# Will this change to a Trainium2 kernel pass its check?

The kernel runs 3 model parts in a row (olmo, olmoed, whisper) on the 8 cores of one Trainium2 chip. It is written with Tile and Bass and kept as a source tree under src/, which a build step joins into one file. The check builds it, runs it in the instruction-level simulator with the race detector on, and compares the outputs with a reference. The source before the change passes.

## The change

~~~diff
--- a/src/olmo/stages.py
+++ b/src/olmo/stages.py
@@ -53,7 +53,7 @@
         query_or_key(k, k.bank(b, [P, CW], F32, f"k{i}"), "k", i)
     project(k, k.vps[0], "w_v", 0, range(0, 4))
     sent = send_statistics(k, 6)
-    k.stream(k.gu_loads[:5], behind=sent, depth=DEPTH)
+    k.stream(k.gu_loads[:4], behind=sent, depth=DEPTH)
     project(k, k.vps[0], "w_v", 0, range(4, KT))
     k.nc.scalar.copy(k.v[0][:], k.vps[0][:])
 def attention(k):
@@ -102,7 +102,7 @@
     o_project(k, 0, (4, 5))
     keep_warm(k, 3, 6)
     o_project(k, 1, (4, 5))
-    k.stream(k.gu_loads[5:] + k.down_loads, behind=k.ex.gate("y0"), depth=DEPTH)
+    k.stream(k.gu_loads[4:] + k.down_loads, behind=k.ex.gate("y0"), depth=DEPTH)
     x_part(k, 1, (6, 7, 4, 5))
     keep_warm_in(k, 14, k.x2ps[1, 0][:])
 def hidden(k):
--- a/src/olmoed/loads.py
+++ b/src/olmoed/loads.py
@@ -38,7 +38,7 @@
         n = 4 if x < XT - 1 else 2
         for i in range(0, 4, n):
             t = k.tile(f"wd{x}_{i}", [128, n, DT], area=area, at=at + i)
-            loads.append(Load((t, src[:, i : i + n]), piece=2048))
+            loads.append(Load((t, src[:, i : i + n])))
             for j in range(n):
                 k.wd[x, i + j] = t[:, j]
     return loads
--- a/src/olmoed/stages.py
+++ b/src/olmoed/stages.py
@@ -58,5 +58,4 @@
     gate_up_half(k, 1, wait=WAIT_UP)
     hidden(k)
     exchange_hidden(k)
-    keep_warm(k, 46, "warm")
 
--- a/src/schedule.py
+++ b/src/schedule.py
@@ -1,6 +1,7 @@
 from src.common.handover import add_halves, store, store_slots, sums_to_all, sums_to_rank0
 from src.common.isa import P
 from src.common.order import follow
+from src.common.products import keep_warm
 from src.olmo import plan as olmo_plan
 from src.olmo import stages as olmo_stages
 from src.olmo.config import D
@@ -29,12 +30,12 @@
         olmo_stages.output_projection(olmo)
         olmoed_constants(olmoed)
         heads = olmoed_loads.attention_loads(olmoed)
-        olmoed.stream([olmoed_loads.small_load(olmoed), *heads[:4]])
+        olmoed.stream([olmoed_loads.small_load(olmoed), *heads[:5]])
         olmo_stages.hidden(olmo)
         sent = olmo_stages.first_sums(olmo)
-        olmoed.stream(heads[4:5], behind=sent)
+        olmoed.stream(heads[5:6], behind=sent)
         sent = olmo_stages.first_rows(olmo, olmoed.x)
-        olmoed.stream(heads[5:] + olmoed_loads.expert_loads(olmoed), behind=sent)
+        olmoed.stream(heads[6:] + olmoed_loads.expert_loads(olmoed), behind=sent)
         olmoed_plan.receive(olmoed, olmo)
         olmoed_stages.prepare(olmoed)
         olmoed_stages.attention(olmoed)
@@ -52,6 +53,7 @@
     return sums
 def run_olmoed(olmo, olmoed, whisper, sums):
     overflow(olmoed)
+    keep_warm(olmoed, 40, "warm")
     with olmoed.ex.phase(olmoed_plan.SUMS, sums):
         vector_tiles(whisper)
         whisper.stream(whisper_loads.first_loads(whisper))
--- a/src/whisper/cross_kv.py
+++ b/src/whisper/cross_kv.py
@@ -7,8 +7,8 @@
 class CrossKV:
     def __init__(self, k):
         self.k, self.fill, self.n, self.keys_done, self.tiles = k, k.fill, 0, False, 0
-        self.memT = k.tile("memT", [128, KT, KEYS], area="later")
-        self.KTp = k.tile("KTp", [128, 3, KEYS], area="later")
+        self.memT = k.tile("memT", [128, KT, KEYS], area="later", at=44)
+        self.KTp = k.tile("KTp", [128, 3, KEYS], area="later", at=59)
         k.nc.gpsimd.memset(self.KTp[0:64, 2, :], 0.0)
         unit = {"T": self.mem_tiles, "K": self.keys, "H": self.last_head_keys, "V": self.values}
         for what in PLAN["kv_order"].split():
--- a/src/whisper/loads.py
+++ b/src/whisper/loads.py
@@ -16,22 +16,19 @@
     return [(t, out, src[lo:hi, :, :]) for out, lo, hi in cuts]
 def first_loads(k):
     k.maps("mem_raw")
-    return [Load(*gb_parts(k, "a"), *row_parts(k, "b_k", "b_v", "b_q", "b_o"))]
+    small = Load(*gb_parts(k, "a"), *row_parts(k, "b_k", "b_v", "b_q", "b_o"))
+    piece = PLAN["piece"]
+    return [small, audio(k, (0, 1), piece), audio(k, (2, 3), piece), weight(k, "w_ck", piece), audio(k, (4, 5), piece)]
 def input_loads(k):
     return [
         weight(k, "w_k"),
         weight(k, "w_v"),
         weight(k, "w_q"),
         Load(*gb_parts(k, "cm"), *row_parts(k, "b_cq", "b_co", "b_down"), *vbias_parts(k)),
-        weight(k, "w_ck"),
-        audio(k, (0,)),
-        audio(k, (1,)),
-        audio(k, (2,)),
         Load(*out_parts(k, "w_o")),
-        audio(k, (3, 4), piece=PLAN["piece"]),
     ]
 def query_loads(k):
-    return [audio(k, (5,), piece=PLAN["piece"]), weight(k, "w_cq", piece=PLAN["piece"])]
+    return [weight(k, "w_cq", piece=PLAN["piece"])]
 def value_loads(k):
     t, src = k.tile("w_up", [128, KT, HID], area="later"), by_partition(k.ins["w_up"])
     up = [(t, t[:, i:i + 2, :], src[:, i:i + 2, :]) for i in range(0, KT, 2)]
--- a/src/whisper/plan.py
+++ b/src/whisper/plan.py
@@ -29,8 +29,8 @@
     sets=("mix", "x1", "maxima", "outputs", "mixA", "mixB", "x2", "down0", "down1", "rows"),
 )
 PLAN = {
-    "warm0": 33, "warm_a": 3, "qkvw": 4, "e3w": 14, "e4w": 17, "e5w": 2, "ln_m": 4,
-    "e1": 10, "e2": 21, "ln_c": 3, "cq": 2, "per_pair": 2,
+    "warm0": 6, "warm_a": 3, "qkvw": 4, "e3w": 14, "e4w": 17, "e5w": 2, "ln_m": 4,
+    "e0": 22, "e1": 4, "e2": 6, "ln_c": 3, "cq": 2, "per_pair": 2,
     "rescale_at": 5,
     "piece": 1280,
     "kv_order": "T00 T01 T10 T11 T20 T21 K00 T30 K01 T31 K02 K03 T40 K04 T41 K05 K06 T50 K07 T51 K08 K09 "
--- a/src/whisper/stages.py
+++ b/src/whisper/stages.py
@@ -27,13 +27,14 @@
 def start(k):
     k.fill = Fill()
     k.gb_a = gain_bias_evac(k, "a", gain_bias_rows(k, "a", "k0"))[0]
+    k.kv = CrossKV(k)
+    k.fill.emit(PLAN["e0"])
     keep_warm(k, PLAN["warm0"], "S1")
 def first_norm(k):
     hT = ln_input(k)
     copy_x_own(k)
     return hT
 def self_attention_half(k, hT):
-    k.kv = CrossKV(k)
     keep_warm(k, PLAN["warm_a"], "S1")
     qkv = project_qkv(k, hT)
     keep_warm(k, PLAN["qkvw"], "S1", 256)
~~~

## Review

The diff moves the construction of CrossKV into start in src/whisper/stages.py, with a fill.emit of 22 units, and pins memT at 44 and KTp at 59. This read of src/whisper/cross_kv.py asks what the units read and write, and which tiles and banks they take.

~~~text
$ cat -n src/whisper/cross_kv.py | sed -n '1,80p'
1	from src.common.isa import AF, BF
2	from src.common.order import apart
3	from src.common.products import contract, copies, transposes
4	from src.whisper.config import GH, KEYS, KT
5	from src.whisper.plan import PLAN
6	from src.whisper.vectors import vbias_columns
7	class CrossKV:
8	    def __init__(self, k):
9	        self.k, self.fill, self.n, self.keys_done, self.tiles = k, k.fill, 0, False, 0
10	        self.memT = k.tile("memT", [128, KT, KEYS], area="later")
11	        self.KTp = k.tile("KTp", [128, 3, KEYS], area="later")
12	        k.nc.gpsimd.memset(self.KTp[0:64, 2, :], 0.0)
13	        unit = {"T": self.mem_tiles, "K": self.keys, "H": self.last_head_keys, "V": self.values}
14	        for what in PLAN["kv_order"].split():
15	            self.fill.add(unit[what[0]], int(what[1]), int(what[2:] or 0))
16	    def need_keys(self):
17	        while not self.keys_done:
18	            self.fill.emit(1)
19	        self.fill.flush()
20	    def need_values(self, t):
21	        while self.tiles <= t:
22	            self.fill.emit(1)
23	        if self.tiles == t + 1:
24	            self.fill.flush()
25	    def frames(self, half):
26	        return slice(384 * half, 384 * half + 384)
27	    def mem_tiles(self, t, half):
28	        k = self.k
29	        at = f"k{(2 * t + half) % 3}" if t < 3 else f"S{t % 2}{'ab'[half]}"
30	        ps = k.bank(at, [128, 5, 128], BF, "memT_ps")
31	        transposes(k, ps, [k.mem_raw[t][:, 5 * half + i::KT] for i in range(5)])
32	        self.fill.flush()
33	        [copy] = copies(k, "DA"[half])
34	        self.fill.later(copy, self.memT[:, 5 * half:5 * half + 5, 128 * t:128 * t + 128], ps[:])
35	    def keys(self, half, i):
36	        k, nc, frames = self.k, self.k.nc, self.frames(half)
37	        if i == 0:
38	            self.fill.flush()
39	            self.kp = [k.bank((("k0", "k1"), ("k2", "t0"))[half][p], name="k_ps") for p in range(2)]
40	        for p, ps in enumerate(self.kp):
41	            weight = k.w_ck[:, i, 128 * p:128 * p + 128]
42	            nc.tensor.matmul(ps[:, 0:384], weight, self.memT[:, i, frames], start=(i == 0), stop=(i == KT - 1))
43	        if i == KT - 1:
44	            if half == 0:
45	                vbias_columns(k, "t0")
46	            for p, ps in enumerate(self.kp):
47	                self.fill.later(nc.scalar.activation, self.KTp[:, p, frames], ps[:, 0:384], AF.Identity, bias=k.vb[:, p:p + 1])
48	    def last_head_keys(self, first, _):
49	        k, nc = self.k, self.k.nc
50	        if first == 0:
51	            self.k4 = k.bank("k0", name="k4_ps")
52	        for i in (first, first + 1):
53	            for half in range(2):
54	                out, frames = self.k4[64 * half:64 * half + 64, 0:384], self.memT[:, i, self.frames(half)]
55	                nc.tensor.matmul(out, k.w_ck[:, i, 256:320], frames, start=(i == 0), stop=(i == KT - 1))
56	        if first == KT - 2:
57	            self.keys_done = True
58	            for half in range(2):
59	                rows = slice(64 * half, 64 * half + 64)
60	                dst = self.KTp[64:128, 2, self.frames(half)]
61	                self.fill.later(nc.scalar.activation, dst, self.k4[rows, 0:384], AF.Identity, bias=k.vb[rows, 2:3])
62	    def values(self, t, part):
63	        k = self.k
64	        if part == 0:
65	            self.fill.flush()
66	            self.n += 1
67	            self.vp = k.bank(f"k{self.n % 2}", name="v_ps")
68	        ps, steps = self.vp, range(5 * part, 5 * part + 5)
69	        contract(k, ps[:, 0:320], lambda i: self.memT[:, i, 128 * t:128 * t + 128], lambda i: k.w_cv[:, i, :], steps, part == 0, part == 1)
70	        if part == 1:
71	            self.tiles += 1
72	            [copy] = copies(k, PLAN["v_evac"][t])
73	            self.fill.later(self.store_values, copy, t, ps)
74	    def store_values(self, copy, t, ps):
75	        evac = copy(self.k.Vaug[:, t, :, 0:64], ps[:, 0:320].rearrange("p (h d) -> p h d", h=GH))
76	        apart(self.k, evac, self.k.ones_fill[t], "values and ones are alternating columns, which Tile takes as one span")
~~~

Units T take banks k0 to k2 for t below 3, else S0 or S1 halves; lines 47 to 61 defer copies, and line 47 needs k.vb from vbias_columns on t0. From PLAN in the diff, this look asks for the order, the areas, the banks and the sets in src/whisper/plan.py.

~~~text
$ cat -n src/whisper/plan.py | sed -n '1,60p'
1	from src.common.arena import Span
2	from src.common.exchange import Phase
3	from src.common.isa import F32
4	from src.whisper.config import COLS, GH, HALF, PAD, T
5	AREAS = {
6	    "early": Span("mid", 0, 64),
7	    "later": Span("low"),
8	    "act": Span("turn", 12),
9	    "act_m": Span("turn", 0, 8),
10	    "x": Span("turn", 8, 4),
11	    "const": Span("rest", 4, 4),
12	    "act_c": Span("rest", 8, 14),
13	    "recv": Span("rest", 23.75),
14	}
15	EARLY = ("w_k", "w_v", "w_q", "w_ck", "w_cq", "w_o")
16	BANK = {"k0": 0, "k1": 1, "k2": 2, "t0": 3, "S0": 4, "S0a": 4, "S0b": 5, "S1": 6, "S1a": 6, "S1b": 7}
17	PHASE = Phase(
18	    "recv",
19	    {
20	        **{name: ([128, n * (8 * HALF + PAD)],) for name, n in (("recs_f", 3), ("recmA", 1), ("recmB", 2))},
21	        "rec1": ([T, 8, 86], F32),
22	        "mrec": ([T, GH], F32),
23	        "orec": ([128, GH, HALF],),
24	        "rec2": ([T, 8, 86], F32),
25	        "recd0": ([T, 8, COLS // 2],),
26	        "recd1": ([T, 8, COLS // 2],),
27	        "recf": ([T, 8, COLS],),
28	    },
29	    sets=("mix", "x1", "maxima", "outputs", "mixA", "mixB", "x2", "down0", "down1", "rows"),
30	)
31	PLAN = {
32	    "warm0": 33, "warm_a": 3, "qkvw": 4, "e3w": 14, "e4w": 17, "e5w": 2, "ln_m": 4,
33	    "e1": 10, "e2": 21, "ln_c": 3, "cq": 2, "per_pair": 2,
34	    "rescale_at": 5,
35	    "piece": 1280,
36	    "kv_order": "T00 T01 T10 T11 T20 T21 K00 T30 K01 T31 K02 K03 T40 K04 T41 K05 K06 T50 K07 T51 K08 K09 "
37	                "K10 K11 K12 K13 K14 K15 K16 K17 K18 K19 H0 H2 H4 H6 H8 "
38	                "V00 V01 V10 V11 V20 V21 V30 V31 V40 V41 V50 V51",
39	    "v_evac": "AAADDD",
40	}
~~~

The lines of CrossKV did not show where start stands among the stages. From the hunk in src/whisper/stages.py, this look asks which banks, emits and warm products stand in start, first_norm and the later stages, and in what order.

~~~text
$ cat -n src/whisper/stages.py | sed -n '1,80p'
1	from src.common.order import Fill
2	from src.common.place import Side
3	from src.common.products import keep_warm
4	from src.whisper.config import HALF, T
5	from src.whisper.cross_attn import cross_attention, cross_maxima, cross_output, cross_queries
6	from src.whisper.cross_kv import CrossKV
7	from src.whisper.layernorm import ln_gathered, ln_input
8	from src.whisper.loads import down_loads, query_loads, value_loads
9	from src.whisper.masks import build_perm, copy_x_own, finish_masks
10	from src.whisper.mlp import mlp
11	from src.whisper.plan import PHASE, PLAN
12	from src.whisper.self_attn import project_qkv, self_attention, self_output
13	from src.whisper.vectors import gain_bias_evac, gain_bias_rows
14	def receive_buffers(k):
15	    shared = PHASE.tiles(k)
16	    for t, n in ((k.recs_f, 3), (k.recmA, 1), (k.recmB, 2)):
17	        k.nc.gpsimd.memset(t[:, 8 * n * HALF:], 0.0)
18	    k.recs = k.recs_f[:, 0:24 * HALF].rearrange("p (r c) -> p r c", r=8)
19	    k.recd = (k.recd0[:], k.recd1[:])
20	    k.nc.gpsimd.memset(k.recf[:, 1:], 0.0)
21	    return shared
22	def prepare(k):
23	    k.maps("gates")
24	    k.side = Side(k, "const")
25	    build_perm(k)
26	    finish_masks(k)
27	def start(k):
28	    k.fill = Fill()
29	    k.gb_a = gain_bias_evac(k, "a", gain_bias_rows(k, "a", "k0"))[0]
30	    keep_warm(k, PLAN["warm0"], "S1")
31	def first_norm(k):
32	    hT = ln_input(k)
33	    copy_x_own(k)
34	    return hT
35	def self_attention_half(k, hT):
36	    k.kv = CrossKV(k)
37	    keep_warm(k, PLAN["warm_a"], "S1")
38	    qkv = project_qkv(k, hT)
39	    keep_warm(k, PLAN["qkvw"], "S1", 256)
40	    self_attention(k, *qkv)
41	    k.stream(query_loads(k), behind=k.gates["mix"])
42	    k.fill.emit(PLAN["e1"])
43	    self_output(k)
44	    k.fill.emit(PLAN["e2"])
45	def cross_attention_half(k):
46	    hT = ln_gathered(k, k.rec1, k.gb_c, k.perm[:], "c")
47	    k.stream(value_loads(k), behind=k.gates["ln_c"])
48	    cross_queries(k, hT)
49	    diag = cross_maxima(k)
50	    k.stream(down_loads(k), behind=k.gates["maxima"])
51	    cross_attention(k, diag)
52	    cross_output(k)
53	def last_norm(k):
54	    k.hT_m = ln_gathered(k, k.rec2, k.gb_m, k.c.ident[0:T, 0:T], "m")
55	def last_product(k):
56	    mlp(k, k.hT_m)
~~~

The lines of CrossKV did not show when mem_raw and w_ck are loaded. From the hunk in src/schedule.py, this look asks what precedes whisper's start: which kernels, phases, streams and areas are open there.

~~~text
$ cat -n src/schedule.py | sed -n '1,80p'
1	from src.common.handover import add_halves, store, store_slots, sums_to_all, sums_to_rank0
2	from src.common.isa import P
3	from src.common.order import follow
4	from src.olmo import plan as olmo_plan
5	from src.olmo import stages as olmo_stages
6	from src.olmo.config import D
7	from src.olmoed import loads as olmoed_loads
8	from src.olmoed import plan as olmoed_plan
9	from src.olmoed import stages as olmoed_stages
10	from src.olmoed.constants import constants as olmoed_constants
11	from src.olmoed.down import down
12	from src.olmoed.overflow import overflow
13	from src.whisper import loads as whisper_loads
14	from src.whisper import plan as whisper_plan
15	from src.whisper import stages as whisper_stages
16	from src.whisper.config import T as TEXT
17	from src.whisper.masks import fills_on_pool, masks_on_pool
18	from src.whisper.vectors import vector_tiles
19	def run(olmo, olmoed, whisper):
20	    olmoed.tile("x", [P, D], area="x")
21	    sums = run_olmo(olmo, olmoed, whisper)
22	    run_olmoed(olmo, olmoed, whisper, sums)
23	    run_whisper(olmo, olmoed, whisper)
24	def run_olmo(olmo, olmoed, whisper):
25	    with olmo.ex.phase(olmo_plan.PHASE, [*olmo_plan.PHASE.tiles(olmo), olmoed.x]):
26	        olmo_stages.start(olmo)
27	        olmo_stages.queries_keys_values(olmo)
28	        olmo_stages.attention(olmo)
29	        olmo_stages.output_projection(olmo)
30	        olmoed_constants(olmoed)
31	        heads = olmoed_loads.attention_loads(olmoed)
32	        olmoed.stream([olmoed_loads.small_load(olmoed), *heads[:4]])
33	        olmo_stages.hidden(olmo)
34	        sent = olmo_stages.first_sums(olmo)
35	        olmoed.stream(heads[4:5], behind=sent)
36	        sent = olmo_stages.first_rows(olmo, olmoed.x)
37	        olmoed.stream(heads[5:] + olmoed_loads.expert_loads(olmoed), behind=sent)
38	        olmoed_plan.receive(olmoed, olmo)
39	        olmoed_stages.prepare(olmoed)
40	        olmoed_stages.attention(olmoed)
41	        olmoed_stages.partial_rows(olmoed)
42	        olmoed_stages.routing(olmoed)
43	        olmoed.stream(olmoed_loads.late_expert_loads(olmoed))
44	        olmoed_stages.finished_rows(olmoed)
45	        olmo_stages.last_rows(olmo)
46	        olmoed.stream(olmoed_loads.down_loads(olmoed, range(5)))
47	        masks_on_pool(whisper)
48	        sums = olmoed_plan.SUMS.tiles(olmoed)
49	        olmoed.nc.gpsimd.memset(olmoed.halves[TEXT:, 1:], 0.0)
50	        olmoed_stages.experts(olmoed)
51	        whisper_stages.prepare(whisper)
52	    return sums
53	def run_olmoed(olmo, olmoed, whisper, sums):
54	    overflow(olmoed)
55	    with olmoed.ex.phase(olmoed_plan.SUMS, sums):
56	        vector_tiles(whisper)
57	        whisper.stream(whisper_loads.first_loads(whisper))
58	        down(olmoed)
59	        sums_to_all(olmoed, olmoed.y, olmoed.halves, TEXT)
60	        fills_on_pool(whisper)
61	        sent = olmoed.ex.let_go(olmoed.y[0:1, 0:1])
62	        whisper.stream(whisper_loads.input_loads(whisper), behind=sent)
63	        whisper_stages.start(whisper)
64	        whisper.tile("x", [P, D], area="x")
65	        add_halves(olmoed, olmoed.halves, whisper.x, range(3), slice(0, TEXT))
66	        sums_to_rank0(olmoed, olmoed.y, olmoed.halves, TEXT)
67	def run_whisper(olmo, olmoed, whisper):
68	    with whisper.ex.phase(whisper_plan.PHASE, whisper_stages.receive_buffers(whisper)):
69	        hT = whisper_stages.first_norm(whisper)
70	        add_halves(olmoed, olmoed.halves, whisper.x, (3,), slice(0, TEXT))
71	        add_halves(olmoed, olmoed.halves, whisper.x, range(4), slice(TEXT, P))
72	        whisper_stages.self_attention_half(whisper, hT)
73	        whisper_stages.cross_attention_half(whisper)
74	        whisper_stages.last_norm(whisper)
75	        stores = [
76	            store(olmo, olmo.out[0:P, :], olmoed.x[:], whisper.nc.sync),
77	            store_slots(olmo, olmo.out[P:, :], olmo.out_all, whisper.nc.sync),
78	            store(olmoed, olmoed.out[:, :], whisper.x[:], whisper.nc.sync),
79	        ]
80	        follow(whisper.tc, stores[0].ins, whisper.gates["ln_m"], "stores behind an exchange")
~~~

PLAN's first 22 units end with K09, whose evacuations are only queued by lines 46 and 47 of cross_kv.py; S1 also serves T3x and T5x. This look asks how Fill in src/common/order.py runs queued copies and whether emit flushes at its end.

~~~text
$ cat -n src/common/order.py | sed -n '1,60p'
1	from concourse import mybir
2	class Pipeline:
3	    def __init__(self, k, name, *hops):
4	        self.sems = {h: k.tc.alloc_semaphore(f"{name}_{h}") for h in hops}
5	        self.count, self.done = dict.fromkeys(hops, 0), {}
6	        self.section = k.tc.tile_critical(name=name, done=self.done)
7	    def __enter__(self):
8	        self.section.__enter__()
9	        return self
10	    def __exit__(self, *error):
11	        for hop, n in self.count.items():
12	            self.done.setdefault((self.sems[hop], n), [])
13	        return self.section.__exit__(*error)
14	    def signal(self, hop, instruction, tiles=()):
15	        instruction.then_inc(self.sems[hop], 1)
16	        self.count[hop] += 1
17	        if tiles:
18	            self.done[self.sems[hop], self.count[hop]] = list(tiles)
19	    def wait(self, engine, hop, count=None):
20	        engine.wait_ge(self.sems[hop], self.count[hop] if count is None else count)
21	class Fill:
22	    def __init__(self):
23	        self.units, self.late = [], []
24	    def add(self, fn, *args):
25	        self.units.append((fn, args))
26	    def emit(self, n):
27	        for _ in range(min(n, len(self.units))):
28	            fn, args = self.units.pop(0)
29	            fn(*args)
30	    def drain(self):
31	        self.emit(len(self.units))
32	        self.flush()
33	    def later(self, fn, *args, **how):
34	        self.late.append((fn, args, how))
35	    def flush(self):
36	        while self.late:
37	            fn, args, how = self.late.pop(0)
38	            fn(*args, **how)
39	def follow(tc, later, earlier, why):
40	    sync = mybir.DependencyInfo(mybir.DependencyClass.Sync, mybir.DependencyReason.DATA)
41	    tc.add_manual_dep(later, earlier.ins.name, sync, reason=why)
42	def apart(k, a, b, why):
43	    k.tc.declare_no_dep(a.ins, b.ins, reason=why)
~~~

The plan puts w_ck in area early at mid 0 to 64, and schedule.py calls first_norm, which calls ln_input, at line 69, after start at line 63. This look asks where whisper calls bank, flush, emit and later, to see which bank is taken between K09 and the flush of its two copies.

~~~text
$ grep -rnE '\.bank\(|def bank|fill\.(emit|flush|later)|area="later"|mem_raw' src
src/olmoed/down.py:7:    ps_y = [k.bank(f"sums{n}", [T, HALF], name="ps_y") for n in range(2)]
src/olmoed/overflow.py:23:    ps = k.bank("sums0", [T, DT], name="ps_y")
src/whisper/cross_attn.py:12:    qps = k.bank("S0a", name="q_ps")
src/whisper/cross_attn.py:20:    k.fill.emit(PLAN["cq"])
src/whisper/cross_attn.py:30:        S = {s: k.bank(f"S{s}", [128, 2, 512], name="sc_ps") for s in heads}
src/whisper/cross_attn.py:38:        k.fill.emit(PLAN["per_pair"])
src/whisper/cross_attn.py:52:    ps = k.bank("t0", name="a_ps")
src/whisper/cross_attn.py:60:    ol = k.bank("k2", name="ol_ps")
src/whisper/cross_attn.py:63:        st = k.bank(("S0a", "S0b", "S1a", "S1b")[t % 4], name="st_ps")
src/whisper/cross_attn.py:76:        k.fill.emit(1)
src/whisper/cross_attn.py:109:    yps = k.bank("t0", name="y2_ps")
src/whisper/stages.py:42:    k.fill.emit(PLAN["e1"])
src/whisper/stages.py:44:    k.fill.emit(PLAN["e2"])
src/whisper/cross_kv.py:10:        self.memT = k.tile("memT", [128, KT, KEYS], area="later")
src/whisper/cross_kv.py:11:        self.KTp = k.tile("KTp", [128, 3, KEYS], area="later")
src/whisper/cross_kv.py:18:            self.fill.emit(1)
src/whisper/cross_kv.py:19:        self.fill.flush()
src/whisper/cross_kv.py:22:            self.fill.emit(1)
src/whisper/cross_kv.py:24:            self.fill.flush()
src/whisper/cross_kv.py:30:        ps = k.bank(at, [128, 5, 128], BF, "memT_ps")
src/whisper/cross_kv.py:31:        transposes(k, ps, [k.mem_raw[t][:, 5 * half + i::KT] for i in range(5)])
src/whisper/cross_kv.py:32:        self.fill.flush()
src/whisper/cross_kv.py:34:        self.fill.later(copy, self.memT[:, 5 * half:5 * half + 5, 128 * t:128 * t + 128], ps[:])
src/whisper/cross_kv.py:38:            self.fill.flush()
src/whisper/cross_kv.py:39:            self.kp = [k.bank((("k0", "k1"), ("k2", "t0"))[half][p], name="k_ps") for p in range(2)]
src/whisper/cross_kv.py:47:                self.fill.later(nc.scalar.activation, self.KTp[:, p, frames], ps[:, 0:384], AF.Identity, bias=k.vb[:, p:p + 1])
src/whisper/cross_kv.py:51:            self.k4 = k.bank("k0", name="k4_ps")
src/whisper/cross_kv.py:61:                self.fill.later(nc.scalar.activation, dst, self.k4[rows, 0:384], AF.Identity, bias=k.vb[rows, 2:3])
src/whisper/cross_kv.py:65:            self.fill.flush()
src/whisper/cross_kv.py:67:            self.vp = k.bank(f"k{self.n % 2}", name="v_ps")
src/whisper/cross_kv.py:73:            self.fill.later(self.store_values, copy, t, ps)
src/whisper/masks.py:20:    k.tile("Vaug", [128, NKT, GH, 128], area="later")
src/whisper/mlp.py:11:    ps = k.bank("t0", name="sum_ps")
src/whisper/mlp.py:19:    U = [k.bank(at, name="up_ps") for at in ("k0", "k1", "k2", "t0")]
src/whisper/mlp.py:35:        sums = [k.bank(b, [128, 4, COLS // 2], name="dn_ps") for b in at]
src/whisper/vectors.py:28:    ps = k.bank(at, [128, KT, n], BF, "gbT_" + t)
src/whisper/vectors.py:36:    ps = k.bank(at, [128, 20], BF, "vbT")
src/whisper/self_attn.py:10:    k_ps, v_ps = k.bank("S0a", name="k_s_ps"), k.bank("S0b", name="v_s_ps")
src/whisper/self_attn.py:12:    q_ps = k.bank("t0", name="q_s_ps")
src/whisper/self_attn.py:39:    s_ps, t_ps = k.bank("S1a", name="sa_ps"), k.bank("S1b", name="st_s_ps")
(79 lines in all)
~~~

From first_norm in src/whisper/stages.py, which calls ln_input imported from src/whisper/layernorm.py, this look asks which banks that norm takes and whether it flushes or emits units of the fill before it takes them.

~~~text
$ cat -n src/whisper/layernorm.py | sed -n '1,60p'
1	from src.common.isa import AF, ALU, BF, F32
2	from src.common.norms import inv_rms
3	from src.common.products import keep_warm, transposes
4	from src.whisper.config import COLS, D, EPS, KT, PAD, T
5	from src.whisper.plan import PLAN
6	EVAC = (("D", (0, 1, 2)), ("A", (3, 4)), ("D", (5, 6, 7)), ("A", (8, 9)))
7	READY = (0, 3, 1, 4, 2, 5, 8, 6, 9, 7)
8	def rstd_of(k, mv, tag):
9	    rstd = k.tile("rstd_" + tag, [T, 1], F32, "const")
10	    inv_rms(k, rstd[:], mv[:, 1:2], EPS)
11	    return rstd
12	def transpose_h(k, h, gb, perm, tag):
13	    nc, (gain, bias) = k.nc, gb
14	    flat = k.tile("hT_" + tag, [128, KT * T + PAD], area="act_m" if tag == "m" else "act")
15	    nc.gpsimd.memset(flat[:, KT * T:], 0.0)
16	    hT = flat[:, 0:KT * T].rearrange("p (k t) -> p k t", k=KT)
17	    views = []
18	    for (_, ks), at in zip(EVAC, ("S0a", "S1a", "S0b", "S1b")):
19	        ps = k.bank(at, [128, len(ks), T], BF, f"tr_{tag}{at}")
20	        views.append(ps)
21	        transposes(k, ps, [h[:, i::KT] for i in ks], perm)
22	    if tag == "c":
23	        k.fill.emit(PLAN["ln_c"])
24	    if tag == "m":
25	        keep_warm(k, PLAN["ln_m"], "t0")
26	    for (eng, ks), ps in zip(EVAC, views):
27	        for n, i in enumerate(ks):
28	            if eng == "D":
29	                nc.vector.tensor_scalar(hT[:, i, :], ps[:, n, :], gain[:, i:i + 1], bias[:, i:i + 1], ALU.mult, ALU.add)
30	            else:
31	                nc.scalar.activation(hT[:, i, :], ps[:, n, :], AF.Identity, bias=bias[:, i:i + 1], scale=gain[:, i:i + 1])
32	    return flat, hT
33	def ln_input(k):
34	    v, x = k.nc.vector, k.x[0:T, 0:D]
35	    st, mv = k.tile("st_a", [T, 4, 6], F32, "const"), k.tile("mv_a", [T, 2], F32, "const")
36	    for i in range(4):
37	        v.bn_stats(st[:, i, :], x[:, 320 * i:320 * (i + 1)])
38	    v.bn_aggr(mv[:], st[:])
39	    rstd = rstd_of(k, mv, "a")
40	    h = k.tile("h_a", [T, D], area="act")
41	    v.tensor_scalar(h[:], x, mv[:, 0:1], rstd[:], ALU.subtract, ALU.mult)
42	    return transpose_h(k, h, k.gb_a, k.perm[:], "a")
43	def residual_payload(k, ps, tag):
44	    pay = k.tile("pay_" + tag, [T, 86], F32, "act_m")
45	    pb = pay[:].bitcast(BF)[:, 0:COLS]
46	    k.nc.vector.tensor_copy(pb, ps)
47	    k.nc.vector.bn_stats(pay[:, 80:86], pb)
48	    return pay
49	def split_residual(k, x, tag):
50	    xb, rest = k.tile("xb_" + tag, [T, COLS], area="act_m"), k.tile("xr_" + tag, [T, COLS], F32, "act_m")
51	    k.nc.gpsimd.tensor_copy(xb[:], x[:])
52	    k.nc.gpsimd.tensor_tensor(rest[:], x[:], xb[:], ALU.subtract)
53	    return xb, rest
54	def ln_gathered(k, rec, gb, perm, tag):
55	    v = k.nc.vector
56	    mv = k.tile("mv_" + tag, [T, 2], F32, "const")
57	    k.gates["ln_" + tag] = v.bn_aggr(mv[:], rec[:, :, 80:86])
58	    rstd = rstd_of(k, mv, tag)
59	    x = rec[:].bitcast(BF)[:, :, 0:COLS]
60	    h = k.tile("h_" + tag, [T, D], area="act_m" if tag == "m" else "act")
~~~

The transposes of ln_input take S1b at layernorm.py lines 18 to 21, while the T51 copy that reads S1b is queued, since emit does not flush. Where is the bank helper defined, and where is a tile released or placed?

~~~text
$ grep -rnE 'def (bank|tile|stream|keep_warm|maps|place|copies|transposes)|release|psum|bank|offset=|at=' src/common
src/common/products.py:6:def copies(k, letters):
src/common/products.py:9:def column_blocks(k, out, width, letters, bank, product):
src/common/products.py:11:        ps, cols = bank(n), slice(width * n, width * (n + 1))
src/common/products.py:15:def transposes(k, ps, blocks, ident=None):
src/common/products.py:29:def keep_warm(k, n, bank, cols=512):
src/common/products.py:31:        ps = k.bank(bank, [P, 512], F32, "warm")
src/common/products.py:34:def keep_warm_in(k, n, ps):
src/common/handover.py:3:    k.ex.swap(x[:], rows, "x", repeat="R (t b) c -> S (R t) (b c)", sizes={"b": 8})
src/common/handover.py:5:    k.ex.swap(halves[0:rows], y[0:rows], "y", repeat="R p f -> S p R f")
src/common/arena.py:26:    def tile(self, name, shape, dtype=BF, at=None):
src/common/arena.py:38:        return self.pool.tile(shape, dtype, name=name, tag=f"{name}_{offset}", offset=offset)
src/common/arena.py:42:        self.psum = stack.enter_context(tc.tile_pool(name="banks", bufs=1, space=PSUM))
src/common/arena.py:46:    def bank(self, i, shape, dtype=F32, name="ps"):
src/common/arena.py:47:        return self.psum.tile(shape, dtype, name=f"{name}_b{i}", tag=f"{name}_b{i}", offset=BANK_BYTES * i)
src/common/arena.py:51:    def tile(self, at, shape, dtype=F32, name="ps"):
src/common/arena.py:52:        return self.arena.bank(self.names.get(at, at), shape, dtype, name)
src/common/arena.py:54:        return self.arena.bank(next(self.turn), shape, dtype)
src/common/stream.py:9:    def tiles(self):
src/common/rope.py:5:def angle_load(k, area, tiles, at=None):
src/common/rope.py:6:    rows = k.tile("angle_rows", [16, 2, tiles, 8, HALF], area=area, at=at)
src/common/exchange.py:13:    def tiles(self, k):
src/common/program.py:13:    def __init__(self, program, name, out, areas, banks=None, turn=()):
src/common/program.py:18:        self.banks = Banks(program.arena, banks or {}, turn)
src/common/program.py:20:    def tile(self, name, shape, dtype=BF, area="small", at=None):
src/common/program.py:25:    def tiles(self, name, n, shape, dtype=BF, area="small"):
src/common/program.py:29:    def maps(self, *names):
src/common/program.py:32:    def bank(self, at, shape=(128, 512), dtype=F32, name="ps"):
src/common/program.py:33:        return self.banks.tile(at, list(shape), dtype, name)
src/common/program.py:35:        return self.banks.next(shape, dtype)
src/common/norms.py:11:    k.ex.swap(every, row, name, repeat=GATHER_ROWS)
~~~

The diff pins memT at 44 and KTp at 59 in area later. What do lib sources say on a tile used after its slot or address goes to another tile: error, release or wait?

~~~text
$ grep -rnE '(after|been|was|already|is) (it was )?(released|overwritten|stale)|use.after.(free|release)|[Dd]eadlock|stale|overlapping tile' lib/concourse
(library or docs, not printed)
~~~

The tile calls of src/common/arena.py lines 38 and 47 pass an offset with a pool tag that carries the name. This look asks which docs state what a later tile at the same offset waits for.

~~~text
$ grep -rnE 'offset=|same offset|overlap|[Rr]elease|last (use|access|read)|[Dd]eadlock' docs
(library or docs, not printed)
~~~

The grep of src/common printed the tile calls of src/common/arena.py without the code around them. This look asks how the arena places at= and sequential offsets, so that memT at 44 and KTp at 59 of area later can be weighed, and how banks are taken.

~~~text
$ cat -n src/common/arena.py | sed -n '1,56p'
1	from itertools import combinations, cycle
2	from typing import NamedTuple
3	from concourse import mybir
4	from src.common.isa import BF, F32, PSUM
5	KIB = 1024
6	ZONES = {"low": (0, 64), "mid": (64, 32), "high": (96, 32), "turn": (128, 32), "const": (160, 8), "rest": (168, 39.75)}
7	BANK_BYTES = 2048
8	class Span(NamedTuple):
9	    zone: str
10	    lo: float = 0
11	    size: float | None = None
12	    over: tuple = ()
13	    def range(self):
14	        start, whole = ZONES[self.zone]
15	        first = int((start + self.lo) * KIB)
16	        return first, first + int((whole - self.lo if self.size is None else self.size) * KIB)
17	def check_areas(layer, spans):
18	    for m, n in combinations(spans, 2):
19	        (a, b), (c, d) = spans[m].range(), spans[n].range()
20	        assert b <= c or d <= a or m in spans[n].over or n in spans[m].over, f"{layer}: areas {m} and {n} share bytes"
21	class Area:
22	    def __init__(self, pool, name, span):
23	        self.pool, self.name, self.places = pool, name, {}
24	        self.lo, self.hi = span.range()
25	        self.next = self.lo
26	    def tile(self, name, shape, dtype=BF, at=None):
27	        size = mybir.dt.size(dtype)
28	        for n in shape[1:]:
29	            size *= n
30	        size = -(-size // 32) * 32
31	        if at is not None:
32	            offset = self.lo + int(at * KIB)
33	        else:
34	            offset, room = self.places.setdefault(name, (self.next, size))
35	            assert size <= room, f"{name}: the first tile of this name was smaller"
36	            self.next = max(self.next, offset + room)
37	        assert self.lo <= offset and offset + size <= self.hi, f"{name}: area {self.name} is {offset + size - self.hi} bytes too small"
38	        return self.pool.tile(shape, dtype, name=name, tag=f"{name}_{offset}", offset=offset)
39	class Arena:
40	    def __init__(self, tc, stack):
41	        self.sbuf = stack.enter_context(tc.tile_pool(name="arena", bufs=1))
42	        self.psum = stack.enter_context(tc.tile_pool(name="banks", bufs=1, space=PSUM))
43	    def areas(self, layer, spans):
44	        check_areas(layer, spans)
45	        return {name: Area(self.sbuf, f"{layer}.{name}", span) for name, span in spans.items()}
46	    def bank(self, i, shape, dtype=F32, name="ps"):
47	        return self.psum.tile(shape, dtype, name=f"{name}_b{i}", tag=f"{name}_b{i}", offset=BANK_BYTES * i)
48	class Banks:
49	    def __init__(self, arena, names, turn):
50	        self.arena, self.names, self.turn = arena, names, cycle(turn)
51	    def tile(self, at, shape, dtype=F32, name="ps"):
52	        return self.arena.bank(self.names.get(at, at), shape, dtype, name)
53	    def next(self, shape, dtype=F32):
54	        return self.arena.bank(next(self.turn), shape, dtype)
~~~

Arena line 47 gives one fixed bank per index, and the docs search pointed to the section on tile offsets in docs/trainium-docs/programming-models/02-tile.md, linked at line 29. What does that page say of a taken slot and waits?

~~~text
$ grep -rnE '[Oo]ffset|displac|last (use|access|read)|[Dd]eadlock|stale|evict|slot|old tile|earlier tile' docs/trainium-docs/programming-models/02-tile.md
(library or docs, not printed)
~~~

The page states that the first write of a tile at an offset waits for the last use of earlier tiles on those bytes, and that, where manual_schedule fixes an engine's order, compilation ends in a deadlock when the slot one instruction waits for is freed solely by an instruction written after it on that engine. It does not show which scheduling mode the kernel uses. Does the check report such a cycle on S1b?

## Verdict

1. The change emits 22 units in start, before ln_input. Counting kv_order at src/whisper/plan.py lines 36 and 37, the last four are K07, T51, K08 and K09.
2. T51 takes S1b (cross_kv.py line 29), bank 7 (plan.py line 16). Its copy, letter A, is only queued (line 34). Fill.emit does not flush (order.py lines 26 to 30), and K08 and K09 do not flush; K10 does (line 38).
3. Before, CrossKV was built after ln_input, so no queued copy crossed that norm. Now transpose_h takes S1b for tr_a (layernorm.py lines 18 to 21) while the T51 copy is unissued. keep_warm on S1 takes bank 6, whose T50 copy T51 flushed.
4. The Tile page says that a first write at an offset waits for the last use of earlier tiles there. The T51 copy comes with K10 in the e1 emit, after ln_input, project_qkv and self_attention. The scalar activations on S1b (layernorm.py line 31) stand ahead of it and need the transposes, which wait for the copy: a cycle. The scheduling mode was not read, so the refusal is likely.
5. memT at 44 and KTp at 59 end at 59 and 63.5 KiB, inside the 64 of low; neighbours in later were not all read, open. The changed load streams, removed piece and moved warm products are open and weigh less; k0 and k1 hold K sums, with no bank call for them seen in ln_input.

Forecast: deadlock.

## The check

~~~text
tile_stack_olmo_olmoed_whisper.py: 49 modules, 2282 lines
E   concourse.bass_interp.DeadlockException: Deadlock detected!
E   Tile tr_aS1b_b7_3511 (needed by I-3512, InstMatmult from src/common/products.py:17) is waiting for a slot of tag 'tr_aS1b_b7' (without tag= or offset=, a tile's tag is its name) of pool 'banks' (bufs=1); live tiles on the bytes of that tag's free slots: memT_ps_b7_3312.
E   If tiles on the same bytes must be live at the same time, give one of them other bytes, for example with offset= or a larger ring window.
Core 0 deadlocked waiting for tile slot tr_aS1b_b7_3511 (space=PSUM, bytes=262144, tag=Some("tr_aS1b_b7_banks_98")) in I-3512
(cores stuck: [0]; every core's waits and its program are in check.log)
1 failed
~~~

## Finding the cause

The check reports the cycle: tr_aS1b_b7_3511 waits for memT_ps_b7_3312. A flush in start would also issue K09's two activations, which read k.vb (cross_kv.py line 47). This look asks what vbias_columns in src/whisper/vectors.py needs.

~~~text
$ cat -n src/whisper/vectors.py | sed -n '1,50p'
1	from src.common.isa import BF, F32
2	from src.common.products import row_on_all, transposes
3	from src.common.stream import as_row
4	from src.whisper.config import COLS, D, KT
5	ROWS = {"b_k": 320, "b_q": 320, "b_v": 320, "b_o": COLS, "b_co": COLS, "b_down": COLS, "b_cq": 320}
6	def vector_tiles(k):
7	    k.gb_rows = {t: k.tile("gb_" + t, [2 * len(t), D], area="early") for t in ("a", "cm")}
8	    k.row = {n: k.tile("row_" + n, [1, w], area="early") for n, w in ROWS.items()}
9	    k.nc.vector.memset(k.tile("vbias", [20, 128], area="early")[:], 0.0)
10	def gb_parts(k, t):
11	    names = [p + c for c in t for p in ("g_", "b_")]
12	    return [(k.gb_rows[t], k.gb_rows[t][i:i + 1, :], as_row(k.ins[n])) for i, n in enumerate(names)]
13	def row_parts(k, *names):
14	    return [(k.row[n], as_row(k.ins[n])) for n in names]
15	def vbias_parts(k):
16	    t, ck = k.vbias, k.ins["b_ck"]
17	    parts = [(t, t[0:2, :], ck[0:256].rearrange("(k p) -> k p", p=128))]
18	    for half in range(2):
19	        parts.append((t, t[2:3, 64 * half:64 * half + 64], ck[256:320].rearrange("(o n) -> o n", o=1)))
20	    parts.append((t, t[3:8, :], k.ins["b_up"][:].rearrange("(k p) -> k p", p=128)))
21	    src = k.ins["b_cv"][:].rearrange("(g c) -> g c", g=4)
22	    for b in range(3):
23	        w = 128 if b < 2 else 64
24	        parts.append((t, t[8 + 4 * b:12 + 4 * b, 0:w], src[:, 128 * b:128 * b + w]))
25	    return parts
26	def gain_bias_rows(k, t, at):
27	    n = 2 * len(t)
28	    ps = k.bank(at, [128, KT, n], BF, "gbT_" + t)
29	    transposes(k, ps, [k.gb_rows[t][:, i::KT] for i in range(KT)], k.c.ident[0:n, 0:n])
30	    return ps
31	def gain_bias_evac(k, t, ps):
32	    gb = k.tile("gbf_" + t, [128, 2 * len(t), KT], F32, "const")
33	    k.nc.vector.tensor_copy(gb[:], ps[:].rearrange("p k i -> p i k"))
34	    return [(gb[:, 2 * i, :], gb[:, 2 * i + 1, :]) for i in range(len(t))]
35	def vbias_columns(k, at):
36	    ps = k.bank(at, [128, 20], BF, "vbT")
37	    k.nc.tensor.transpose(ps[:], k.vbias[:], k.c.ident[0:20, 0:20])
38	    k.nc.vector.tensor_copy(k.tile("vb", [128, 8], F32, "const")[:], ps[:, 0:8])
39	    k.nc.vector.tensor_copy(k.tile("bcv", [128, 12], area="const")[:], ps[:, 8:20])
40	def open_with_bias(k, ps, name):
41	    row_on_all(k, ps, k.row[name][:, 0:ps.free_size()], stop=False)
~~~

The check's message gave one waiting slot, and the manual scheduling mode is unknown. This look asks what check.log lists of memT_ps_b7_3312, its users and other live tiles or waits around it.

~~~text
$ grep -rnE 'memT_ps_b|tr_aS1b|waiting for|k_ps_b' check.log
2:Core 0, ins I-3513, InstMatmult from src/common/products.py:17 deadlocked waiting for instruction I-3512, InstMatmult from src/common/products.py:17 to start in instruction I-3513
3:Core 0, ins I-3522, InstActivation from src/whisper/layernorm.py:31 deadlocked waiting for instruction I-3512, InstMatmult from src/common/products.py:17 to complete in instruction I-3522
4:Core 0, ins I-3522, InstActivation from src/whisper/layernorm.py:31 deadlocked waiting for instruction I-3513, InstMatmult from src/common/products.py:17 to complete in instruction I-3522
5:Core 0, ins I-3523, InstActivation from src/whisper/layernorm.py:31 deadlocked waiting for instruction I-3513, InstMatmult from src/common/products.py:17 to complete in instruction I-3523
6:Core 0, ins I-3523, InstActivation from src/whisper/layernorm.py:31 deadlocked waiting for instruction I-3522, InstActivation from src/whisper/layernorm.py:31 to start in instruction I-3523
7:Core 0, ins I-3525, InstTensorCopy from src/whisper/masks.py:31 deadlocked waiting for instruction I-3523, InstActivation from src/whisper/layernorm.py:31 to start in instruction I-3525
8:Core 0, ins I-3532, InstMatmult from src/common/products.py:33 deadlocked waiting for instruction I-3513, InstMatmult from src/common/products.py:17 to start in instruction I-3532
9:Core 0, ins I-3533, InstMatmult from src/common/products.py:33 deadlocked waiting for instruction I-3532, InstMatmult from src/common/products.py:33 to start in instruction I-3533
10:Core 0, ins I-3534, InstMatmult from src/common/products.py:33 deadlocked waiting for instruction I-3533, InstMatmult from src/common/products.py:33 to start in instruction I-3534
11:Core 0, ins I-3541, InstMatmult from src/whisper/self_attn.py:16 deadlocked waiting for instruction I-3534, InstMatmult from src/common/products.py:33 to start in instruction I-3541
12:Core 0, ins I-3542, InstMatmult from src/common/products.py:5 deadlocked waiting for instruction I-3541, InstMatmult from src/whisper/self_attn.py:16 to start in instruction I-3542
13:Core 0, ins I-3543, InstMatmult from src/common/products.py:5 deadlocked waiting for instruction I-3542, InstMatmult from src/common/products.py:5 to start in instruction I-3543
14:Core 0, ins I-3544, InstMatmult from src/common/products.py:5 deadlocked waiting for instruction I-3543, InstMatmult from src/common/products.py:5 to start in instruction I-3544
15:Core 0, ins I-3545, InstMatmult from src/common/products.py:5 deadlocked waiting for instruction I-3544, InstMatmult from src/common/products.py:5 to start in instruction I-3545
16:Core 0, ins I-3546, InstMatmult from src/common/products.py:5 deadlocked waiting for instruction I-3545, InstMatmult from src/common/products.py:5 to start in instruction I-3546
17:Core 0, ins I-3547, InstMatmult from src/common/products.py:5 deadlocked waiting for instruction I-3546, InstMatmult from src/common/products.py:5 to start in instruction I-3547
[cut]
~~~

The layernorm.py lines did not show whether Tile keeps the order of the source. This look asks whether src turns on manual scheduling and where.

~~~text
$ grep -rnE 'manual_schedule|area="early"|EARLY|"act"|\.flush\(\)' src
src/olmoed/experts.py:46:    act, hid = k.tile("act", [128, F], F32, "late"), k.tile("hid", [128, F], area="late")
src/olmoed/routing.py:6:    mask = k.tile("mask", [T, n], area="early")
src/olmoed/routing.py:13:    take = k.tile("take_all", [T, n, CAP], area="early")
src/olmoed/routing.py:24:    mask = k.tile("count_mask", [16, 8 * X], area="early")
src/olmoed/attention.py:23:    k.qk[i] = k.tile(f"qk{i}", TURNS, area="early")
src/olmoed/attention.py:26:    k.tile("v", [T, HL, HD], area="early")
src/olmoed/attention.py:29:    qkT, heads = k.tile("qkT", [HD, 2 * HL, T], area="early"), [k.qk[i][:, 2 * h : 2 * h + 2] for i in range(2) for h in range(HL)]
src/olmoed/attention.py:42:    s, p = k.tile("s", [T, HL, T], F32, "early"), k.tile("p", [T, HL, T], area="early")
src/olmoed/attention.py:54:    pT = k.tile("pT", [T, HL, T], area="early")
src/olmoed/attention.py:61:    k.nc.scalar.copy(out=k.tile("mixT", [HD, HL, T], area="early")[:], in_=ps[:])
src/main.py:23:        with tc.manual_schedule():
src/whisper/cross_attn.py:27:    mloc = k.tile("mloc", [T, GH], F32, "act")
src/whisper/cross_attn.py:88:    oth, own = k.tile("oth", [128, GH, HALF], area="act"), k.tile("own", [128, GH, HALF], F32, "act")
src/whisper/cross_attn.py:92:    osum, rl = k.tile("osum", [128, GH, HALF], F32, "act"), k.tile("rl_c", [64, GH, HALF], F32, "act")
src/whisper/cross_kv.py:19:        self.fill.flush()
src/whisper/cross_kv.py:24:            self.fill.flush()
src/whisper/cross_kv.py:32:        self.fill.flush()
src/whisper/cross_kv.py:38:            self.fill.flush()
src/whisper/cross_kv.py:65:            self.fill.flush()
src/whisper/masks.py:14:    g.memset(k.tile("QBs", [128, 3, 2, HALF], area="act")[:], 0.0)
src/whisper/masks.py:15:    k.tile("mix", [128, HALF, 3], area="act")
src/whisper/masks.py:16:    k.tile("mixA", [128, HALF], area="act")
src/whisper/masks.py:17:    g.memset(k.tile("mixB", [128, HALF, 2], area="act")[64:128, :, 1:2], 0.0)
src/whisper/masks.py:18:    g.memset(k.tile("QBf", [128, 6 * T + PAD], area="act")[:], 0.0)
src/whisper/masks.py:31:    k.nc.scalar.copy(k.tile("x_own", [T, COLS], area="act")[:], k.x[0:T, own(k, COLS)])
src/whisper/plan.py:8:    "act": Span("turn", 12),
src/whisper/plan.py:15:EARLY = ("w_k", "w_v", "w_q", "w_ck", "w_cq", "w_o")
src/whisper/vectors.py:7:    k.gb_rows = {t: k.tile("gb_" + t, [2 * len(t), D], area="early") for t in ("a", "cm")}
src/whisper/vectors.py:8:    k.row = {n: k.tile("row_" + n, [1, w], area="early") for n, w in ROWS.items()}
src/whisper/vectors.py:9:    k.nc.vector.memset(k.tile("vbias", [20, 128], area="early")[:], 0.0)
src/whisper/self_attn.py:18:    kT = k.tile("kT", [128, 3, T], area="act")
src/whisper/self_attn.py:19:    v = k.tile("v", [T, GH + 1, 64], area="act")
src/whisper/self_attn.py:32:    d = k.tile(name, [n, GH, n], area="act")
src/whisper/self_attn.py:57:    pT = k.tile("pT_s", [T, GH, HALF], area="act")
src/whisper/self_attn.py:64:    rl = k.tile("rl_s", [128, 3, HALF], F32, "act")
src/whisper/layernorm.py:14:    flat = k.tile("hT_" + tag, [128, KT * T + PAD], area="act_m" if tag == "m" else "act")
src/whisper/layernorm.py:40:    h = k.tile("h_a", [T, D], area="act")
src/whisper/layernorm.py:60:    h = k.tile("h_" + tag, [T, D], area="act_m" if tag == "m" else "act")
src/whisper/loads.py:3:from src.whisper.plan import EARLY, PLAN
src/whisper/loads.py:6:    return weight_load(k, name, "early" if name in EARLY else "later", piece)
(44 lines in all)
~~~

src/main.py line 23 schedules manually, so written order binds; check.log shows the ScalarE evacuations of layernorm.py line 31 waiting for the transposes. vbias_columns evacuates on VectorE with k.vb written before K09's activations, so a flush can precede ln_input. Does it remove the cycle on S1b?

The message names tr_aS1b_b7_3511, taken by the transposes of ln_input on S1b, waiting for the slot of memT_ps_b7_3312, the bank of T51. The change puts CrossKV and fill.emit(PLAN["e0"]) into start in src/whisper/stages.py. Its 22 units end T51, K08, K09; Fill.emit leaves the queued copies unissued, and K08 and K09 do not flush. The scalar copy of T51 is therefore written only when K10 flushes, in the e1 emit after ln_input and self_attention. Under manual_schedule the transpose I-3512 waits for that copy, the activations at layernorm.py line 31 (I-3522, I-3523) wait for I-3512 and I-3513, and the copy stands behind them on the same engine. The setting line is the added emit without a flush.

~~~diff
--- a/src/whisper/stages.py
+++ b/src/whisper/stages.py
@@ -29,6 +29,7 @@
     k.gb_a = gain_bias_evac(k, "a", gain_bias_rows(k, "a", "k0"))[0]
     k.kv = CrossKV(k)
     k.fill.emit(PLAN["e0"])
+    k.fill.flush()
     keep_warm(k, PLAN["warm0"], "S1")
 def first_norm(k):
     hT = ln_input(k)
~~~

The build likely passes the scheduler: the T51 copy and the two K09 activations are written before the norm, so bank 7 is free when tr_aS1b is taken. The run likely matches the reference. The risk left is an unread one in the changed loads or in area later.

~~~text
tile_stack_olmo_olmoed_whisper.py: 49 modules, 2283 lines
E   concourse.bass_interp.DeadlockException: Deadlock detected!
E   Tile y1_ps_b3_3696 (needed by I-3697, InstMatmult from src/common/products.py:25) is waiting for a slot of tag 'y1_ps_b3' (without tag= or offset=, a tile's tag is its name) of pool 'banks' (bufs=1); live tiles on the bytes of that tag's free slots: k_ps_b3_3687.
E   If tiles on the same bytes must be live at the same time, give one of them other bytes, for example with offset= or a larger ring window.
Core 0 deadlocked waiting for tile slot y1_ps_b3_3696 (space=PSUM, bytes=262144, tag=Some("y1_ps_b3_banks_98")) in I-3697
(cores stuck: [0]; every core's waits and its program are in check.log)
1 failed
~~~

The flush removed the S1b cycle, and the message now names y1_ps on bank 3, t0, held by k_ps. K10 takes k2 and t0 at cross_kv.py line 39, while the e1 units stand ahead of self_output. Which banks does src/whisper/self_attn.py take after e1?

~~~text
$ cat -n src/whisper/self_attn.py | sed -n '1,80p'
1	from src.common.exchange import GATHER
2	from src.common.isa import ALU, F32, bcast_lead, bcast_mid
3	from src.common.products import contract
4	from src.common.softmax import exponents, inverse_ln, row_max
5	from src.whisper.config import COLS, GH, HALF, KT, PAIR_AT, T
6	from src.whisper.layernorm import residual_payload, split_residual
7	from src.whisper.vectors import gain_bias_evac, gain_bias_rows, open_with_bias
8	def project_qkv(k, hTs):
9	    nc, (flat, hT) = k.nc, hTs
10	    k_ps, v_ps = k.bank("S0a", name="k_s_ps"), k.bank("S0b", name="v_s_ps")
11	    pk = k_ps[:, 0:3 * T].rearrange("p (a t) -> p a t", a=3)
12	    q_ps = k.bank("t0", name="q_s_ps")
13	    pq = q_ps[:, 0:3 * HALF].rearrange("p (a t) -> p a t", a=3)
14	    def proj(ps, n, w, t):
15	        for p, at in enumerate(PAIR_AT):
16	            nc.tensor.matmul(ps[:, p, :], k.row[n][:, at:at + 128], k.c.ones[0:1, 0:t], start=True, stop=False)
17	            contract(k, ps[:, p, :], lambda i: w[:, i, at:at + 128], lambda i: hT[:, i, 0:t], range(KT), first=False)
18	    kT = k.tile("kT", [128, 3, T], area="act")
19	    v = k.tile("v", [T, GH + 1, 64], area="act")
20	    nc.gpsimd.memset(v[:, GH, :], 0.0)
21	    proj(pk, "b_k", k.w_k, T)
22	    nc.scalar.copy(kT[:], pk[:])
23	    open_with_bias(k, v_ps[:, 0:320], "b_v")
24	    contract(k, v_ps[:, 0:320], lambda i: flat[:, T * i:T * i + 128], lambda i: k.w_v[:, i, :], range(KT), first=False)
25	    nc.scalar.copy(v[:, 0:GH, :], v_ps[0:T, 0:320].rearrange("t (h d) -> t h d", h=GH))
26	    proj(pq, "b_q", k.w_q, HALF)
27	    nc.vector.tensor_scalar(k.QBs[64:128, :, 1, :], pq[64:128, :, :], 0.125, None, ALU.mult)
28	    nc.scalar.mul(k.QBs[0:64, 0:2, 0, :], pq[0:64, 0:2, :], 0.125)
29	    return kT, v
30	def diagonals(k, ident, x, name):
31	    n = x.shape[0]
32	    d = k.tile(name, [n, GH, n], area="act")
33	    k.nc.vector.tensor_tensor(d[:], bcast_lead(ident, GH), bcast_mid(x[:], n), ALU.mult)
34	    return d
35	def head_at(h):
36	    return (h // 2, h % 2) if h < 4 else (2, 1)
37	def self_attention(k, kT, v):
38	    nc, QB, ident, ones = k.nc, k.QBs, k.c.ident, k.c.ones
39	    s_ps, t_ps = k.bank("S1a", name="sa_ps"), k.bank("S1b", name="st_s_ps")
40	    s5 = s_ps[0:HALF, 0:GH * T].rearrange("q (h k) -> q h k", h=GH)
41	    nc.tensor.matmul(s5[:], ident[0:HALF, 0:HALF], bcast_lead(k.maskq[:], GH), start=True, stop=False)
42	    for h in range(GH):
43	        p, s = head_at(h)
44	        nc.tensor.matmul(s5[:, h, :], QB[:, p, s, :], kT[:, p, :], start=False, stop=(h == GH - 1))
45	    gb = gain_bias_rows(k, "cm", "k1")
46	    nm = k.tile("nm_s", [HALF, GH], F32, "const")
47	    row_max(k, nm[:], s5[:])
48	    diag = diagonals(k, ident[0:HALF, 0:HALF], nm, "diag_s")
49	    k.gb_c, k.gb_m = gain_bias_evac(k, "cm", gb)
50	    tq = GH * HALF
51	    t5 = t_ps[0:T, 0:tq]
52	    nc.tensor.matmul(t5.rearrange("k (h q) -> k h q", h=GH), ident[0:T, 0:T], bcast_lead(k.maskk[:], GH), start=True, stop=False)
53	    for p in range(3):
54	        q = QB[:, p, p // 2:, :].rearrange("d s t -> d (s t)")
55	        nc.tensor.matmul(t5[:, 2 * HALF * p:min(2 * HALF * (p + 1), tq)], kT[:, p, :], q, start=False, stop=False)
56	    nc.tensor.matmul(t5, ones[0:HALF, 0:T], diag[:].rearrange("q h t -> q (h t)"), start=False, stop=True)
57	    pT = k.tile("pT_s", [T, GH, HALF], area="act")
58	    exponents(k, pT[:], t5.rearrange("k (h q) -> k h q", h=GH))
59	    O, L = k.bank("S0a", [128, 3, HALF], name="o_s_ps"), k.bank("S0b", [128, 3, HALF], name="l_s_ps")
60	    def per_head(dst, src):
61	        for h in range(GH):
62	            lo, n = 64 * (h % 2), (1 if h < 4 else 2)
63	            nc.tensor.matmul(dst[lo:lo + 64 * n, h // 2, :], src(h, n), pT[:, h, :], start=True, stop=True)
64	    rl = k.tile("rl_s", [128, 3, HALF], F32, "act")
65	    per_head(L, lambda h, n: ones[0:T, 0:64 * n])
66	    inverse = inverse_ln(k, rl[:], L[:])
67	    next(inverse)
68	    per_head(O, lambda h, n: v[:, h:h + n, :].rearrange("t h d -> t (h d)"))
69	    next(inverse)
70	    k.gates["mix"] = nc.vector.tensor_tensor(k.mix[:].rearrange("p t b -> p b t"), O[:], rl[:], ALU.mult)
71	    k.ex.swap(k.recs, k.mix[:].rearrange("p t b -> p (t b)"), "mix", repeat=GATHER)
72	def self_output(k):
73	    nc = k.nc
74	    yps = k.bank("t0", name="y1_ps")
75	    y, at = yps[:, 0:COLS], [(g, b) for g in range(4) for b in range(3)]
76	    open_with_bias(k, y, "b_o")
77	    nc.tensor.matmul(y, k.c.ident[0:T, :], k.x_own[:], start=False, stop=False)
78	    mixT = lambda i: k.recs_f[:, 288 * at[i][0] + at[i][1]:288 * at[i][0] + at[i][1] + 3 * 127 + 1:3]
79	    contract(k, y, mixT, lambda i: k.w_o[:, *at[i], :], range(len(at)), first=False)
80	    pay = residual_payload(k, yps[0:T, 0:COLS], "1")
~~~

The counts e1 and e2 shift where the H units and the queued K19 activations fall. This look asks whether the cross stages in src/whisper/cross_attn.py, named by the bank grep, flush before they take t0 and k2 and how many units they emit.

~~~text
$ cat -n src/whisper/cross_attn.py | sed -n '8,80p'
8	from src.whisper.self_attn import diagonals
9	from src.whisper.vectors import open_with_bias
10	def cross_queries(k, hTs):
11	    nc, QB, hT = k.nc, k.QB, hTs[1]
12	    qps = k.bank("S0a", name="q_ps")
13	    for p, at in enumerate(PAIR_AT):
14	        bias = k.row["b_cq"][:, at:at + 128]
15	        nc.tensor.matmul(qps[:, T * p:T * p + T], bias, k.c.ones[0:1, 0:T], start=(p == 0), stop=False, skip_group_check=True)
16	    for n, i in enumerate(READY):
17	        for p, at in enumerate(PAIR_AT):
18	            weight, out = k.w_cq[:, i, at:at + 128], qps[:, T * p:T * p + T]
19	            nc.tensor.matmul(out, weight, hT[:, i, :], start=False, stop=(n == KT - 1), skip_group_check=True)
20	    k.fill.emit(PLAN["cq"])
21	    q3 = qps[:, 0:3 * T].rearrange("p (a t) -> p a t", a=3)
22	    nc.scalar.mul(QB[64:128, :, 1, :], q3[64:128, :, :], 0.125)
23	    nc.vector.tensor_scalar(QB[0:64, 0:2, 0, :], q3[0:64, 0:2, :], 0.125, None, ALU.mult)
24	def cross_maxima(k):
25	    nc, KTp = k.nc, k.kv.KTp
26	    k.kv.need_keys()
27	    mloc = k.tile("mloc", [T, GH], F32, "act")
28	    for p in range(3):
29	        heads = (0, 1) if p < 2 else (1,)
30	        S = {s: k.bank(f"S{s}", [128, 2, 512], name="sc_ps") for s in heads}
31	        for n in range(2):
32	            for s in heads:
33	                at, rows = T * (2 * p + s), slice(64 * s, 64 * s + 64)
34	                nc.tensor.matmul(S[s][:, n, 0:384], k.QBf[rows, at:at + 128], KTp[rows, p, 384 * n:384 * n + 384], start=True, stop=True)
35	        for s in heads:
36	            h = min(2 * p + s, GH - 1)
37	            row_max(k, mloc[:, h:h + 1], S[s][0:T, :, 0:384], AX.XY, negate=False)
38	        k.fill.emit(PLAN["per_pair"])
39	    swapped = [(k.mrec[0:HALF, :], mloc[HALF:T, :]), (k.mrec[HALF:T, :], mloc[0:HALF, :])]
40	    k.ex.to_pair(swapped, "maxima", [k.mrec[:]])
41	    k.tile("mb", [T, GH], area="const")
42	    k.gates["maxima"] = nc.vector.tensor_copy(k.mb[:], mloc[:])
43	    return diagonals(k, k.nident[:], k.mb, "diag_c")
44	def rescale(k):
45	    v = k.nc.vector
46	    theirs, top, a = k.tile("mb_r", [T, GH], area="const"), k.tile("top", [T, GH], F32, "const"), k.tile("a", [T, GH], F32, "const")
47	    v.tensor_copy(theirs[:], k.mrec[:])
48	    v.tensor_tensor(top[:], k.mb[:], theirs[:], ALU.max)
49	    v.tensor_tensor(top[:], k.mb[:], top[:], ALU.subtract)
50	    exponents(k, a[:], top[:])
51	    d = diagonals(k, k.c.ident[0:T, 0:T], a, "diag_a")
52	    ps = k.bank("t0", name="a_ps")
53	    k.nc.tensor.matmul(ps[:, 0:480], k.c.ones[0:T, :], d[:].rearrange("q h t -> q (h t)"), start=True, stop=True)
54	    A = k.tile("A", [128, GH, T], F32, "act_c")
55	    k.nc.scalar.copy(A[:], ps[:, 0:480].rearrange("p (h t) -> p h t", h=GH))
56	    return A
57	def weigh_frames(k, diag):
58	    nc, QB, KTp = k.nc, k.QB, k.kv.KTp
59	    pT = k.tile("pT_c", [128, NKT, GH * T], area="act_c")
60	    ol = k.bank("k2", name="ol_ps")
61	    dg = diag[:].rearrange("q h t -> q (h t)")
62	    def scores(t):
63	        st = k.bank(("S0a", "S0b", "S1a", "S1b")[t % 4], name="st_ps")
64	        nc.tensor.matmul(st[:, 0:480], k.c.ones[0:T, :], dg, start=True, stop=False)
65	        for p in range(3):
66	            cols, q = slice(2 * T * p, min(2 * T * (p + 1), 5 * T)), QB[:, p, p // 2:, :].rearrange("d s t -> d (s t)")
67	            nc.tensor.matmul(st[:, cols], KTp[:, p, 128 * t:128 * t + 128], q, start=False, stop=(p == 2))
68	        exponents(k, pT[:, t, :], st[:, 0:480])
69	    def weighted(t):
70	        k.kv.need_values(t)
71	        for h in range(GH):
72	            nc.tensor.matmul(ol[:, T * h:T * h + T], k.Vaug[:, t, h, :], pT[:, t, T * h:T * h + T],
73	                             start=(t == 0 and h == 0), stop=(t == NKT - 1 and h == GH - 1), skip_group_check=True)
74	    for t in range(NKT):
75	        scores(t)
76	        k.fill.emit(1)
77	        if t >= 2:
78	            weighted(t - 2)
79	        if t == PLAN["rescale_at"]:
80	            A = rescale(k)
~~~

Self_attn.py line 45 takes k1 and line 74 takes t0, while cross_maxima flushes through need_keys before its score banks. Units 23 to 26, now in e1, are K10 to K13, which hold t0 open. Does moving the four units of e1 behind self_output, with e0 kept at 22, cure the wait?

The message names y1_ps on bank 3, taken at src/whisper/self_attn.py line 74 as t0, waiting for k_ps_b3_3687. With e0 at 22, start ends with K09, and the four units of e1 at src/whisper/stages.py are K10, K11, K12 and K13. K10 takes k2 and t0 (cross_kv.py line 39) and its sum ends at K19. Those later units are written after self_output, on the same TensorE order, so y1_ps can never take its slot. The counts in src/whisper/plan.py, e0 22 and e1 4, set it off; before, e1 10 ended at T31. With e0 22 and the flush, half 0, opened in start, is closed before self_attention takes k1 at line 45.

~~~diff
--- a/src/whisper/plan.py
+++ b/src/whisper/plan.py
@@ -30,7 +30,7 @@
 )
 PLAN = {
     "warm0": 6, "warm_a": 3, "qkvw": 4, "e3w": 14, "e4w": 17, "e5w": 2, "ln_m": 4,
-    "e0": 22, "e1": 4, "e2": 6, "ln_c": 3, "cq": 2, "per_pair": 2,
+    "e0": 22, "e1": 0, "e2": 10, "ln_c": 3, "cq": 2, "per_pair": 2,
     "rescale_at": 5,
     "piece": 1280,
     "kv_order": "T00 T01 T10 T11 T20 T21 K00 T30 K01 T31 K02 K03 T40 K04 T41 K05 K06 T50 K07 T51 K08 K09 "
~~~

The scheduler likely accepts the order: K10 takes t0 after y1_ps is read, the total of e0, e1 and e2 stays 32, so K19 closes t0 and k2 before the cross stages. The run then likely matches the reference; loads and area later remain less certain.

~~~text
tile_stack_olmo_olmoed_whisper.py: 49 modules, 2283 lines
Relative error of output 0 in the simulator: 4.606e-03
Relative error of output 1 in the simulator: 5.827e-03
Relative error of output 2 in the simulator: 6.940e-03
1 passed
~~~

The fix was run again with one part left out at a time (lines of the changed kernel):
- src/whisper/plan.py:33: needed; without it: E   concourse.bass_interp.DeadlockException: Deadlock detected!
- src/whisper/stages.py:32: needed; without it: E   concourse.bass_interp.DeadlockException: Deadlock detected!

## Why

The changed src/whisper/stages.py emits 22 units in start. T51 takes S1b, bank 7; its scalar copy stays queued until K10, after ln_input. The ln_input transposes on S1b wait for that copy, which is written behind scalar activations that wait for them. The first build stopped there: tr_aS1b waited for memT_ps.

The first try flushed the copy but slipped by keeping e1 at 4: K10 to K13 opened k2 and t0 before self_output, and y1_ps waited for k_ps on bank 3. With e1 0 and e2 10 it passed; leaving out either part brought a deadlock back.

In these runs the build failed when S1b or t0 was taken while a queued copy from it, or the rest of an open K sum on it, was written later, and passed when neither was taken in that state.

Read before the verdict: src/whisper/cross_kv.py:1-80, src/whisper/plan.py:1-60, src/whisper/stages.py:1-80, src/schedule.py:1-80, src/common/order.py:1-60, src/whisper/layernorm.py:1-60, src/common/arena.py:1-56.
